# Will this change to a Trainium2 kernel pass its check?

The kernel runs 3 model parts in a row (internlm, longf, tinymoe) on the 8 cores of one Trainium2 chip. It is written with Tile and Bass and kept as a source tree under src/, which a build step joins into one file. The check builds it, runs it in the instruction-level simulator with the race detector on, and compares the outputs with a reference. The source before the change passes.

## The change

~~~diff
--- a/src/internlm/output.py
+++ b/src/internlm/output.py
@@ -5,13 +5,14 @@
 from src.common.types import CORES, ENGINE, F32, P
 from src.internlm.config import FAR_COLUMNS, OWN, QUERIES, READ, ROWS, SPOT, TILES
 HALVES = rows.columns(0, READ, READ // 2)
-def near_part(k, link, plan, i, engines=("act", "dve")):
-    part = plan.near_part.take()
+def near_part(k, plan, i, engines=("act", "dve")):
+    part = plan.shares[i] = plan.near_part.take()
     for columns, engine in zip(HALVES, engines):
         bank = (k.parts if i else k.far).take("share", [P, READ // 2], F32)
         chain(k.nc, bank[:], [(plan.mixed[i][:, g, :], plan.w_near[:, g, columns]) for g in range(QUERIES)])
         copy(k.nc, engine, part[:, columns], bank[:])
-    rows.scatter(link, plan.near_parts[i][:], part[:])
+def send_part(link, plan, i):
+    rows.scatter(link, plan.near_parts[i][:], plan.shares[i][:])
 def own_rows(plan, i):
     return plan.y_rows[(i - 1) * SPOT : (i - 1) * SPOT + ROWS, :] if i else plan.y_first[:]
 def sum_rows(k, plan, i):
--- a/src/internlm/plan.py
+++ b/src/internlm/plan.py
@@ -64,7 +64,7 @@
         self.small = s.ring("small", [P, 4, QUERIES], F32, 4, "attn1")
         self.mix = k.area(X_OWN, Y_ALL).ring("mix", [P, QUERIES, P], BF16, TILES, "attn1-attn2")
         self.scaled, self.flipped, self.projected, self.raws, self.heads = {}, {}, {}, {}, {}
-        self.scores, self.scored, self.weighted, self.mixed, self.far_sums = {}, {}, {}, {}, {}
+        self.scores, self.scored, self.weighted, self.mixed, self.shares, self.far_sums = {}, {}, {}, {}, {}, {}
     def angles_of(self, i):
         part = next(n for n, tiles in enumerate(ANGLE_PARTS) if i in tiles)
         return [t[:, i - ANGLE_PARTS[part][0], :] for t in self.angles[part]]
--- a/src/schedule.py
+++ b/src/schedule.py
@@ -84,7 +84,8 @@
             "flip_weights": lambda i, *engines: attention1.flip_weights(k, p, i, engines or ("dve", "act")),
             "score": lambda i: attention1.score_heads(k, p, i),
             "mix": lambda i: attention1.mix_values(k, p, i),
-            "near_part": lambda i, *engines: output1.near_part(k, self.link, p, i, engines or ("act", "dve")),
+            "near_part": lambda i, *engines: output1.near_part(k, p, i, engines or ("act", "dve")),
+            "send_part": lambda i: output1.send_part(self.link, p, i),
             "near_sum": lambda i: output1.near_sum(k, self.link, p, i),
             "heads": lambda i: output1.gather_heads(self.link, p, i),
             "far_out": lambda i: output1.project_far(k, p, i),
--- a/src/score.py
+++ b/src/score.py
@@ -30,6 +30,7 @@
 end_weights = step("end_weights")
 mix = step("mix")
 near_part = step("near_part")
+send_part = step("send_part")
 near_sum = step("near_sum")
 heads = step("heads")
 far_out = step("far_out")
@@ -77,37 +78,39 @@
 load_lift = step("load_lift")
 load_lower = step("load_lower")
 INTERNLM = (
-    spread_gain(), wake(20), scale(0), flip(0), stats(0), load_w_o(), load_biases(), load_rows(), load_lift(1, 0),
+    spread_gain(), wake(20), scale(0), flip(0), stats(0), load_w_o(), load_biases(), load_rows(),
     kv(0, 0), scale(1), flip(1), stats(1), kv(0, 1), raise_key(), turn_key(), scale(2), load_heads(), load_far(),
     kv(1, 0), kv(1, 1), flip_key(), flip(2), stats(2), q(1, 0), q(1, 1), scale(3), raise_heads(1), turn(1), kv(2, 0),
     flip(3), stats(3), kv(2, 1), flip_heads(1), q(2, 0), score(1), begin_weights(1), q(2, 1), raise_heads(2), end_weights(1), turn(2),
-    kv(3, 0), late_consts(), kv(3, 1), flip_weights(1), scale(4), q(3, 0), flip_heads(2), mix(1), q(3, 1), raise_heads(3),
-    score(2), begin_weights(2), turn(3), near_part(1, "act", "act"), square(4, 0), flip(4), flip_heads(3), end_weights(2), score(3),
-    near_consts(), flip_weights(2, "act", "act"), begin_weights(3), kv(4, 0), mix(2), kv(4, 1), end_weights(3), flip_weights(3), near_part(2),
-    square(4, 1), add_squares(4), mix(3), q(4, 0), near_part(3), q(4, 1), raise_heads(4), turn(4),
+    kv(3, 0), late_consts(), kv(3, 1), flip_weights(1), scale(4), q(3, 0), flip_heads(2), mix(1), heads(1), q(3, 1), raise_heads(3),
+    score(2), begin_weights(2), turn(3), near_part(1, "act", "act"), send_part(1), square(4, 0), flip(4), flip_heads(3), end_weights(2),
+    score(3), near_consts(), flip_weights(2, "act", "act"), begin_weights(3), kv(4, 0), mix(2), heads(2), kv(4, 1), end_weights(3),
+    flip_weights(3), near_part(2), send_part(2), square(4, 1), add_squares(4), mix(3), q(4, 0), near_part(3), send_part(3), q(4, 1),
+    raise_heads(4), turn(4),
 )
 CROSSING = (
-    near_sum(1), wake(10), near_sum(2), wake(10), near_sum(3), wake(10), mark_sent(1), load_lift(1, 1, after=1), load_lift(0, 1),
-    flip2(0), project2(0), flip2(1), project2(1), wake(4), flip2(2), project2(2, 1, 2), mark(2), hold_sends(2), heads(1),
+    near_sum(1), wake(10), near_sum(2), wake(10), near_sum(3), wake(10),
+    flip2(0), project2(0), flip2(1), project2(1), wake(4), flip2(2), mark(1), hold_sends(1), heads(3), load_lift(1, 0, after=1),
+    project2(2, 1, 2),
 )
 LONGF = (
-    near_attend(0), near_attend(1), near(0), wake(16), near_attend(2), near_attend(3), heads(2), mark_sent(3),
-    load_lift(0, 0, after=3), load_lower(0), load_small(),
+    near_attend(0), near_attend(1), near(0), wake(16), near_attend(2), near_attend(3), mark_sent(2),
+    load_lift(1, 1, after=2), load_lift(0), load_small(),
     flip_heads(4), score(4), project2(2, 0), q(0, 0), begin_weights(4), q(0, 1), raise_query(), flip_rows(),
-    near(1), far_out(1), near(2), near(3), far_copy(1), near(4), wake(8), near(5), near(6), heads(3),
+    near(1), far_out(1), near(2), near(3), far_copy(1), near(4), wake(8), near(5), near(6), mark_sent(3), load_lower(0, after=3),
     end_weights(4), far_out(2), far_copy(2), flip_weights(4), wake(8), mix(4),
-    near(7), near_part(4, "act", "act"), near(8), heads(4), mark_sent(4), load_lift(2, 1, after=4), load_lift(2, 0),
+    near(7), near_part(4, "act", "act"), near(8), send_part(4), mark_sent(4), load_lift(2, 1, after=4), load_lift(2, 0), heads(4),
     merge_gains(), turn_query(), far_out(3), far_copy(3), weigh2(0), flip_query(), wake(8),
 )
 TINYMOE = (
-    flip3(), keep3(), lift(0, 0), flip_weights2(0), mix2(0), weigh2(1), lift(0, 1), near_sum(4), score(0), lift(0, 2), begin_weights(0),
-    flip_weights2(1), mix2(1), lift(0, 3), end_weights(0), scales(), lift(1, 0), flip_weights(0), factors(), lift(1, 1), mix(0), heads(0),
-    gate(0), flip2(3), far_out(4), far_copy(4), project2(3), lift(1, 2), weigh2(2), lift(1, 3), weigh2(3), gate(1), flip_weights2(2),
-    flip_weights2(3), mix2(2), mix2(3), load_own(), links(0), own(0), near_part(0), load_lower(1), load_lift(3),
-    load_lower(2), far_out(0), far_copy(0), lift(2, 0), lift(2, 1),
-    spread_norm(0), spread_norm(1), first_sum(), lower(0), lift(2, 2), lift(2, 3), own(1), gate(2), lower(1), own(2), mark_sent(6),
-    load_lift(4, after=6), load_lower(3), load_lower(4), expert(3), own_lift(0), own_lift(1), own_lift(2),
+    flip3(), keep3(), lift(0, 0), lift(0, 1), flip_weights2(0), lift(0, 2), mix2(0), weigh2(1), lift(0, 3), near_sum(4), score(0), lift(1, 0),
+    begin_weights(0), flip_weights2(1), lift(1, 1), mix2(1), end_weights(0), scales(), lift(1, 2), flip_weights(0), factors(), lift(1, 3),
+    mix(0), heads(0), gate(0), flip2(3), lift(2, 0), gate(1), project2(3), lift(2, 1), weigh2(2), lift(2, 2), weigh2(3), lift(2, 3),
+    flip_weights2(2), far_out(4), far_copy(4), mix2(2), flip_weights2(3), mix2(3), load_own(), links(0), own(0), load_lower(1), load_lift(3),
+    load_lower(2), spread_norm(0), far_out(0), far_copy(0), near_part(0), send_part(0),
+    spread_norm(1), lower(0), gate(2), lower(1), own(1), expert(3), own(2), mark_sent(6), load_lift(4, after=6), load_lower(3), load_lower(4),
+    expert(4), own_lift(0), own_lift(1), own_lift(2), first_sum(),
     own_lower(0), own_lower(1), own_lower(2), own(3), own_lower(3), own_lower(4), own_lower(5), own(4), links(1), send_far(),
-    store_near(1, 2, 3, 4), store_far(), expert(4), own(5), lower(4), finish(0), own(6), own(7), finish(1), finish(2),
+    store_near(1, 2, 3, 4), store_far(), lower(4), own(5), finish(0), own(6), own(7), finish(1), finish(2),
 )
 
~~~

## Review

The diff splits near_part into near_part and send_part in src/internlm/output.py, and reorders heads, load_lift, mark and hold_sends in src/score.py. This look at the whole of output.py asks which tiles the scatter, near_sum and gather_heads use, and whether any later line depends on the scatter being inside near_part.

~~~text
$ cat -n src/internlm/output.py | sed -n '1,70p'
1	from src.common import rows
2	from src.common.evac import copy
3	from src.common.first import on_first
4	from src.common.pe import chain
5	from src.common.types import CORES, ENGINE, F32, P
6	from src.internlm.config import FAR_COLUMNS, OWN, QUERIES, READ, ROWS, SPOT, TILES
7	HALVES = rows.columns(0, READ, READ // 2)
8	def near_part(k, link, plan, i, engines=("act", "dve")):
9	    part = plan.near_part.take()
10	    for columns, engine in zip(HALVES, engines):
11	        bank = (k.parts if i else k.far).take("share", [P, READ // 2], F32)
12	        chain(k.nc, bank[:], [(plan.mixed[i][:, g, :], plan.w_near[:, g, columns]) for g in range(QUERIES)])
13	        copy(k.nc, engine, part[:, columns], bank[:])
14	    rows.scatter(link, plan.near_parts[i][:], part[:])
15	def own_rows(plan, i):
16	    return plan.y_rows[(i - 1) * SPOT : (i - 1) * SPOT + ROWS, :] if i else plan.y_first[:]
17	def sum_rows(k, plan, i):
18	    out, spot = own_rows(plan, i), slice((i - 1) * SPOT, (i - 1) * SPOT + ROWS) if i else slice(0, ROWS)
19	    mine = k.consts.ident[: OWN + ROWS, i * ROWS : (i + 1) * ROWS]
20	    for columns, engine in zip(HALVES, ("act", "dve")):
21	        bank = k.flips.take("sums", [P, READ // 2], F32)[spot, :]
22	        chain(k.nc, bank, [(mine, plan.x_rows[:, columns]), (k.consts.owners(), plan.near_parts[i][:, columns])])
23	        copy(k.nc, engine, out[:, columns], bank)
24	def near_sum(k, link, plan, i):
25	    sum_rows(k, plan, i)
26	    rows.gather(link, plan.y_near[i][:], own_rows(plan, i))
27	def gather_heads(link, plan, i):
28	    link.gather(plan.mix_all[i][:], plan.mixed[i][:], "R e g t -> S e R g t")
29	def own_far(plan, i):
30	    return plan.y_far[:, i * FAR_COLUMNS : (i + 1) * FAR_COLUMNS]
31	def project_far(k, plan, i):
32	    out = plan.far_sums[i] = k.far.take("far", [P, FAR_COLUMNS], F32)
33	    heads = [(plan.mix_all[i][:, r, g, :], plan.w_far[:, r, g, :]) for r in range(CORES) for g in range(QUERIES)]
34	    chain(k.nc, out[:], [(k.consts.ident[:], own_far(plan, i)), *heads])
35	def copy_far(k, plan, i):
36	    copy(k.nc, "act", own_far(plan, i), plan.far_sums[i][:])
37	def send_far(link, plan):
38	    pairs = [(lambda rank: plan.far[rank, :, :], plan.y_far[:]), (lambda rank: plan.first[rank, :, :], plan.y_first[:])]
39	    plan.landed = link.to_first([plan.far[:, :, :], plan.first[:, :, :]], pairs)
40	def store_near(k, plan, tiles):
41	    def store():
42	        for i in tiles:
43	            k.nc.sync.dma_start(out=k.outs[0][i * P : (i + 1) * P, 0:READ], in_=plan.y_near[i][:])
44	    on_first(k.tc, store)
45	def store_far(k, link, plan):
46	    out, far, queue = k.outs[0], plan.far[1:, :, :].rearrange("r p c -> p r c"), k.nc.sync
47	    def store():
48	        own = plan.y_far[:].rearrange("p (i c) -> p i c", i=TILES)
49	        queue.dma_start(out=out[:, READ : READ + FAR_COLUMNS].rearrange("(i p) c -> p i c", p=P), in_=own)
50	        queue.dma_start(out=out[0:ROWS, 0:READ], in_=plan.y_first[:])
51	        queue.dma_start(out=out[ROWS:P, 0:READ].rearrange("(r t) c -> r t c", t=ROWS), in_=plan.first[1:, :, :])
52	        for i in range(TILES):
53	            others = out[i * P : (i + 1) * P, READ + FAR_COLUMNS :].rearrange("t (r c) -> t r c", c=FAR_COLUMNS)
54	            queue.dma_start(out=others, in_=far[:, :, i * FAR_COLUMNS : (i + 1) * FAR_COLUMNS])
55	    link.collect([plan.landed], store, ENGINE.SP)
~~~

Lines 14 and 22 show that the scatter reads part and that sum_rows reads plan.near_parts[i]; the new send_part keeps that order before near_sum. From the src/schedule.py hunk, this look asks what mark, mark_sent, hold_sends, links and first_sum do with their arguments, since the diff moves or renumbers most of them.

~~~text
$ cat -n src/schedule.py | sed -n '25,104p'
25	from src.tinymoe.pipeline import Pipeline
26	from src.tinymoe.plan import Plan as Plan3
27	LATER_SENDS = 9
28	class Schedule:
29	    def __init__(self, k):
30	        self.k = k
31	        self.one, self.two, self.three = Plan1(k), Plan2(k), Plan3(k)
32	        self.links = ExitStack()
33	        self.link = self.mark = None
34	        self.steps = self.internlm() | self.longf() | self.tinymoe()
35	    def connect(self, outs, sends, stream=None, spare=0):
36	        self.links.close()
37	        self.link = self.links.enter_context(exchange(self.k.tc, outs, sends, stream, spare))
38	    def play(self, steps):
39	        for step in steps:
40	            self.mark = step.after
41	            self.steps[step.name](*step.numbers)
42	    def load(self, loads):
43	        self.k.stream.load(loads, self.mark)
44	    def begin(self):
45	        self.load(loads1.first_loads(self.k, self.one))
46	        self.core, self.pool_core = self.k.nc.sync.partition_id(), self.k.nc.gpsimd.partition_id()
47	        one, two = self.one, self.two
48	        near = [t for i in range(1, TILES1) for t in (one.near_parts[i], one.y_near[i])]
49	        arrivals = (*near, *one.mix_all, two.near_mix_all, two.near_parts, two.near_out_rows)
50	        self.connect([t[:] for t in arrivals], len(arrivals), spare=LATER_SENDS)
51	    def internlm(self):
52	        k, p = self.k, self.one
53	        def kv(i, c):
54	            if c == 0:
55	                qkv1.open_bank(k, p, i)
56	            qkv1.project(k, p, i, c, (1, 2), c == 0, (i, c) == (0, 1))
57	        def q(i, c):
58	            if (i, c) == (0, 0):
59	                qkv1.open_bank(k, p, i)
60	            qkv1.project(k, p, i, c, (0,), (i, c) == (0, 0), c == 1)
61	        return {
62	            "load_w_o": lambda: self.load(loads1.output_loads(k, p, self.core)),
63	            "load_far": lambda: self.load(loads1.far_loads(k, p, self.pool_core)),
64	            "stats": lambda i: tokens1.statistics(k, p, i, self.pool_core),
65	            "square": lambda i, half: tokens1.square_half(k, p, i, half),
66	            "add_squares": lambda i: tokens1.add_squares(k, p, i, self.pool_core),
67	            "flip": lambda i: tokens1.flip_tokens(k, p, i),
68	            "spread_gain": lambda: tokens1.spread_gain(k, p),
69	            "scale": lambda i: tokens1.scale_tokens(k, p, i),
70	            "kv": kv,
71	            "q": q,
72	            "raise_heads": lambda i: qkv1.scale_heads(k, p, i),
73	            "raise_key": lambda: qkv1.scale_heads(k, p, 0, qkv1.KEY),
74	            "raise_query": lambda: qkv1.scale_heads(k, p, 0, qkv1.QUERY),
75	            "turn": lambda i: qkv1.turn_heads(k, p, i),
76	            "turn_key": lambda: qkv1.turn_heads(k, p, 0, qkv1.KEY),
77	            "turn_query": lambda: qkv1.turn_heads(k, p, 0, qkv1.QUERY),
78	            "flip_key": lambda: qkv1.flip_heads(k, p, 0, qkv1.KEY),
79	            "flip_query": lambda: qkv1.flip_heads(k, p, 0, qkv1.QUERY),
80	            "flip_heads": lambda i: qkv1.flip_heads(k, p, i),
81	            "weigh": lambda i: attention1.weigh(k, p, i),
82	            "begin_weights": lambda i: attention1.begin_weights(k, p, i),
83	            "end_weights": lambda i: attention1.end_weights(k, p, i),
84	            "flip_weights": lambda i, *engines: attention1.flip_weights(k, p, i, engines or ("dve", "act")),
85	            "score": lambda i: attention1.score_heads(k, p, i),
86	            "mix": lambda i: attention1.mix_values(k, p, i),
87	            "near_part": lambda i, *engines: output1.near_part(k, self.link, p, i, engines or ("act", "dve")),
88	            "near_sum": lambda i: output1.near_sum(k, self.link, p, i),
89	            "heads": lambda i: output1.gather_heads(self.link, p, i),
90	            "far_out": lambda i: output1.project_far(k, p, i),
91	            "far_copy": lambda i: output1.copy_far(k, p, i),
92	            "first_sum": lambda: output1.sum_rows(k, p, 0),
93	            "send_far": lambda: output1.send_far(self.link, p),
94	            "store_near": lambda *tiles: output1.store_near(k, p, tiles),
95	            "store_far": lambda: output1.store_far(k, self.link, p),
96	        }
97	    def longf(self):
98	        k, p = self.k, self.two
99	        def own_links():
100	            self.connect([t[:] for t in (p.mix_all, p.midT_all, *p.parts, self.one.near_parts[0])], 5, "own")
101	        def last_links():
102	            arrivals = (p.midT_all[:], self.three.parts[:], self.three.y_all[:], self.one.far[:, :, :], self.one.first[:, :, :])
103	            self.connect(arrivals, 4, "last")
104	        group = attention2.near_group()
~~~

Lines 48 to 50 show one exchange for the near parts and y_near of the tiles from 1 on and for mix_all, and lines 42 and 43 show that a load passes self.mark to the stream; the definitions of mark_sent, hold_sends and links were not in those lines. This look, following the same file, asks what they do.

~~~text
$ cat -n src/schedule.py | sed -n '104,180p'
104	        group = attention2.near_group()
105	        tile = attention2.tile_group
106	        near_steps = (
107	            lambda: near.begin_projection(k, p, self.one),
108	            lambda: near.end_projection(k, p),
109	            lambda: near.norm_mid(k, p),
110	            lambda: near.flip_mid(k, p),
111	            lambda: near.lift(k, p),
112	            lambda: near.begin_lower(k, p),
113	            lambda: near.lower(k, self.link, p),
114	            lambda: near.sum_parts(k, p),
115	            lambda: near.norm_sums(k, self.link, p),
116	        )
117	        near_attention = (
118	            lambda: attention2.score_heads(k, p, group),
119	            lambda: attention2.soften(k, p, group),
120	            lambda: attention2.flip_weights(k, p, group),
121	            lambda: (attention2.mix_values(k, p, group, p.near_mix[:]), attention2.gather_near(self.link, p)),
122	        )
123	        own_steps = (
124	            lambda: attention2.scatter_own(self.link, p),
125	            lambda: own.project(k, p),
126	            lambda: own.gather_mid(k, self.link, p),
127	            lambda: own.scatter_parts(self.link, p, 0),
128	            lambda: own.scatter_parts(self.link, p, 1),
129	            lambda: own.add(k, p),
130	            lambda: own.finish(k, p),
131	            lambda: own.send(self.link, p),
132	        )
133	        return {
134	            "mark": lambda n: k.marks.pass_by(k.nc.tensor, n),
135	            "mark_sent": lambda n: k.marks.pass_by(k.nc.gpsimd, n),
136	            "hold_sends": lambda n: k.marks.hold_sends(n),
137	            "late_consts": lambda: k.consts.late(),
138	            "wake": lambda n: keep_warm(k.nc, k.flips.take("warm", [P, P], F32)[:], k.consts.ident[:], n),
139	            "warm": lambda n, bank=0: keep_warm(k.nc, k.arena.psum("warm", [P, 512], F32, bank)[:], p.w_o[:, 0, 0:512], 2 * n),
140	            "near_consts": lambda: near.constants(k, p),
141	            "flip_rows": lambda: params2.flip_rows(k, p),
142	            "spread_norm": lambda n: own.spread_norm(k, p, n),
143	            "flip2": lambda j: tokens2.flip_tokens(k, p, self.one, j),
144	            "project2": lambda j, *parts: qkv2.project(k, p, j, *parts or (qkv2.KEY, qkv2.QUERY, qkv2.VALUE)),
145	            "links": lambda n: (own_links, last_links)[n](),
146	            "load_heads": lambda: self.load(loads2.head_loads(k, p, self.pool_core)),
147	            "load_biases": lambda: self.load(loads2.bias_loads(k, p, self.core)),
148	            "load_rows": lambda: self.load(loads2.row_loads(k, p)),
149	            "load_own": lambda: loads2.load_own_rows(k, p, self.one),
150	            "weigh2": lambda j: attention2.weigh(k, p, tile(j)),
151	            "flip_weights2": lambda j: attention2.flip_weights(k, p, tile(j)),
152	            "mix2": lambda j: attention2.mix_values(k, p, tile(j), attention2.owned(p, j)),
153	            "near_attend": lambda n: near_attention[n](),
154	            "near": lambda n: near_steps[n](),
155	            "own": lambda n: own_steps[n](),
156	            "own_lift": lambda f: own.lift(k, p, f),
157	            "own_lower": lambda s: own.lower(k, p, s),
158	        }
159	    def tinymoe(self):
160	        k, p = self.k, self.three
161	        sums, hidden = {}, {}
162	        def lift(x, *quarters):
163	            for quarter in quarters or range(4):
164	                experts3.lift(k, p, x, quarter, sums.setdefault(x, []))
165	        def gate(x):
166	            hidden[x] = experts3.gate(k, p, x, sums[x])
167	        pipeline = Pipeline(k.tc)
168	        def step(x):
169	            hidden[x] = pipeline.step(k, p, x, hidden[x - 1], self.sums)
170	        def lower(x):
171	            if x == 0:
172	                self.sums = experts3.output_banks(k)
173	            experts3.lower(k, p, x, hidden[x], self.sums)
174	        last_steps = (
175	            lambda: (output3.partial(k, p, self.sums), output3.scatter(self.link, p)),
176	            lambda: output3.finish(k, self.link, p),
177	            lambda: self.link.collect(
178	                [self.two.landed, p.landed],
179	                lambda: (own.store_output(k, self.two), output3.store(k, p)),
180	                ENGINE.SP,
~~~

The diff's mark, mark_sent, hold_sends and after names are passed through the schedule, and play sets self.mark from step.after at line 40. This look asks which lines of src/ define and use these marks and the exchange with its spare sends.

~~~text
$ grep -rnE 'mark|hold|spare|def exchange|class Step|class Stream|near_part\b|mix_all|\.scatter\(|areas?\(' src
src/tinymoe/output.py:9:    link.scatter(plan.parts[:], plan.part[:], "R t (S c) -> S t R c")
src/tinymoe/plan.py:21:        s = k.area(WORK + 2048, WORK_END - 3296)
src/tinymoe/plan.py:28:        d = k.area(D + 3520, GATHERED)
src/tinymoe/plan.py:35:        self.hidden = k.area(D, D + 1536).ring("hidden3", [P, HIDDEN_STEPS, TOKENS], BF16, 2, "moe-moe2")
src/tinymoe/plan.py:36:        s = k.area(WORK_END - 160, WORK_END)
src/tinymoe/plan.py:40:        s = k.area(D + 28_672, D + 36_864)
src/score.py:2:class Step(NamedTuple):
src/score.py:32:near_part = step("near_part")
src/score.py:57:mark = step("mark")
src/score.py:58:mark_sent = step("mark_sent")
src/score.py:59:hold_sends = step("hold_sends")
src/score.py:85:    score(2), begin_weights(2), turn(3), near_part(1, "act", "act"), square(4, 0), flip(4), flip_heads(3), end_weights(2), score(3),
src/score.py:86:    near_consts(), flip_weights(2, "act", "act"), begin_weights(3), kv(4, 0), mix(2), kv(4, 1), end_weights(3), flip_weights(3), near_part(2),
src/score.py:87:    square(4, 1), add_squares(4), mix(3), q(4, 0), near_part(3), q(4, 1), raise_heads(4), turn(4),
src/score.py:90:    near_sum(1), wake(10), near_sum(2), wake(10), near_sum(3), wake(10), mark_sent(1), load_lift(1, 1, after=1), load_lift(0, 1),
src/score.py:91:    flip2(0), project2(0), flip2(1), project2(1), wake(4), flip2(2), project2(2, 1, 2), mark(2), hold_sends(2), heads(1),
src/score.py:94:    near_attend(0), near_attend(1), near(0), wake(16), near_attend(2), near_attend(3), heads(2), mark_sent(3),
src/score.py:99:    near(7), near_part(4, "act", "act"), near(8), heads(4), mark_sent(4), load_lift(2, 1, after=4), load_lift(2, 0),
src/score.py:106:    flip_weights2(3), mix2(2), mix2(3), load_own(), links(0), own(0), near_part(0), load_lower(1), load_lift(3),
src/score.py:108:    spread_norm(0), spread_norm(1), first_sum(), lower(0), lift(2, 2), lift(2, 3), own(1), gate(2), lower(1), own(2), mark_sent(6),
src/schedule.py:33:        self.link = self.mark = None
src/schedule.py:35:    def connect(self, outs, sends, stream=None, spare=0):
src/schedule.py:37:        self.link = self.links.enter_context(exchange(self.k.tc, outs, sends, stream, spare))
src/schedule.py:40:            self.mark = step.after
src/schedule.py:43:        self.k.stream.load(loads, self.mark)
src/schedule.py:49:        arrivals = (*near, *one.mix_all, two.near_mix_all, two.near_parts, two.near_out_rows)
src/schedule.py:50:        self.connect([t[:] for t in arrivals], len(arrivals), spare=LATER_SENDS)
src/schedule.py:87:            "near_part": lambda i, *engines: output1.near_part(k, self.link, p, i, engines or ("act", "dve")),
src/schedule.py:100:            self.connect([t[:] for t in (p.mix_all, p.midT_all, *p.parts, self.one.near_parts[0])], 5, "own")
src/schedule.py:134:            "mark": lambda n: k.marks.pass_by(k.nc.tensor, n),
src/schedule.py:135:            "mark_sent": lambda n: k.marks.pass_by(k.nc.gpsimd, n),
src/schedule.py:136:            "hold_sends": lambda n: k.marks.hold_sends(n),
src/schedule.py:175:            lambda: (output3.partial(k, p, self.sums), output3.scatter(self.link, p)),
src/internlm/output.py:8:def near_part(k, link, plan, i, engines=("act", "dve")):
src/internlm/output.py:9:    part = plan.near_part.take()
src/internlm/output.py:14:    rows.scatter(link, plan.near_parts[i][:], part[:])
src/internlm/output.py:28:    link.gather(plan.mix_all[i][:], plan.mixed[i][:], "R e g t -> S e R g t")
src/internlm/output.py:33:    heads = [(plan.mix_all[i][:, r, g, :], plan.w_far[:, r, g, :]) for r in range(CORES) for g in range(QUERIES)]
src/internlm/plan.py:24:        s, self.w = k.area(C + 20_480, C + 36_864), [[None] * len(WEIGHTS) for _ in range(CHUNKS)]
src/internlm/plan.py:30:        self.mix_all = [a.sbuf("mix_all", [P, CORES, QUERIES, P], BF16, GATHERED + 4096 * i, "load-crit2") for i in tiles]
(87 lines in all)
~~~

Lines 134 to 136 of src/schedule.py bind mark to the tensor engine, mark_sent to the gpsimd engine and hold_sends to k.marks. The previous list was cut at 40 lines. This look asks where pass_by, hold_sends and the stream's load are defined and where the marks and stream are made.

~~~text
$ grep -rnE 'def pass_by|def hold_sends|marks\b|def load|k\.stream|\.ring\(|\.recycle' src
src/tinymoe/plan.py:23:        self.gated = s.ring("gated", [P, HIDDEN_STEPS, TOKENS], F32, 2, "moe-moe2")
src/tinymoe/plan.py:24:        self.lifted = s.ring("lifted", [P, HIDDEN_STEPS, TOKENS], F32, 2, "moe-moe2")
src/tinymoe/plan.py:35:        self.hidden = k.area(D, D + 1536).ring("hidden3", [P, HIDDEN_STEPS, TOKENS], BF16, 2, "moe-moe2")
src/schedule.py:42:    def load(self, loads):
src/schedule.py:43:        self.k.stream.load(loads, self.mark)
src/schedule.py:134:            "mark": lambda n: k.marks.pass_by(k.nc.tensor, n),
src/schedule.py:135:            "mark_sent": lambda n: k.marks.pass_by(k.nc.gpsimd, n),
src/schedule.py:136:            "hold_sends": lambda n: k.marks.hold_sends(n),
src/internlm/plan.py:37:        self.near_part = s.ring("near_part", [P, READ], BF16, 2, "attn1-attn2")
src/internlm/plan.py:57:        self.raw = s.ring("raw", [P, TURNED, HEAD], BF16, 1, "attn1")
src/internlm/plan.py:58:        self.qk = s.ring("qk", [P, TURNED, HEAD], BF16, 1, "attn1")
src/internlm/plan.py:59:        self.part = s.ring("part", [P, 2, TURNED, HEAD], BF16, 1, "attn1")
src/internlm/plan.py:62:        self.weights = s.ring("weights", [P, TILES, P], BF16, 2, "attn1")
src/internlm/plan.py:63:        self.weightsT = s.ring("weightsT", [P, TILES, QUERIES, P], BF16, 1, "attn1")
src/internlm/plan.py:64:        self.small = s.ring("small", [P, 4, QUERIES], F32, 4, "attn1")
src/internlm/plan.py:65:        self.mix = k.area(X_OWN, Y_ALL).ring("mix", [P, QUERIES, P], BF16, TILES, "attn1-attn2")
src/common/stream.py:11:    def __init__(self, tc, marks, ring=12, soft=3):
src/common/stream.py:12:        self.tc, self.nc, self.marks, self.count = tc, tc.nc, marks, 0
src/common/stream.py:15:    def load(self, loads, mark=None):
src/common/stream.py:21:                    self.marks.hold(getattr(self.nc, group[0][1].queue), mark)
src/common/order.py:4:    def pass_by(self, engine, n):
src/common/order.py:9:    def hold_sends(self, n):
src/common/program.py:11:        self.marks = Marks(tc)
src/common/program.py:12:        self.stream = Stream(tc, self.marks)
src/longf/plan.py:21:        self.weights = s.ring("weights2", [P, 3, P], BF16, 4, "attn2-crit2")
src/longf/plan.py:22:        self.weightsT = s.ring("weights2T", [P, 3, P], BF16, 4, "attn2-crit2")
src/longf/plan.py:23:        self.small = s.ring("small2", [P, 4, HEADS], F32, 4, "attn2-crit2")
src/longf/plan.py:34:        self.xT = s.ring("x2T", [P, STEPS, P], BF16, 2, "attn2-crit2")
src/longf/plan.py:42:        self.near_wide = s.ring("near_wide", [NEAR, WIDTH], BF16, 1, "crit2")
src/longf/plan.py:52:        self.scratch = s.ring("scratch2", [P, 24], F32, 2, "crit2-ffn2")
src/longf/loads.py:27:def load_own_rows(k, plan, before):
src/build.py:158:def load(name):
~~~

The list points to src/common/program.py lines 11 and 12 for the marks and the stream, to src/common/order.py for pass_by, and to src/internlm/plan.py line 37, where near_part has two buffers. From line 11 on, this look asks how the PSUM rings k.parts, k.far and k.flips of output.py lines 11, 21 and 32 are laid out, and with how many slots.

~~~text
$ cat -n src/common/program.py | sed -n '1,60p'
1	from src.common.arena import END, SMALL, Area, Arena, Banks
2	from src.common.consts import Consts
3	from src.common.order import Marks
4	from src.common.stream import Stream
5	CONSTANTS_END = SMALL + 1376
6	class Program:
7	    def __init__(self, tc, ins, outs, stack):
8	        self.tc, self.nc, self.ins, self.outs = tc, tc.nc, ins, outs
9	        self.arena = Arena(tc, stack)
10	        self.consts = Consts(self.nc, Area(self.arena, SMALL, CONSTANTS_END))
11	        self.marks = Marks(tc)
12	        self.stream = Stream(tc, self.marks)
13	        self.flips = Banks(self.arena, [0, 1])
14	        self.spread = Banks(self.arena, [2, 3, 4, 5])
15	        self.pairs = Banks(self.arena, [2, 3])
16	        self.wide = Banks(self.arena, [4, 5, 0, 1], width=2)
17	        self.turns = Banks(self.arena, [5, 4])
18	        self.mixes = Banks(self.arena, [5])
19	        self.heads = Banks(self.arena, [7, 6])
20	        self.parts = Banks(self.arena, [4, 5])
21	        self.far = Banks(self.arena, [6, 7])
22	        self.near = Banks(self.arena, [2, 3])
23	        self.scores = Banks(self.arena, [4, 5, 0, 1, 0, 1, 0, 1, 0, 1])
24	        self.sums = Banks(self.arena, [6, 7])
25	        self.lifts = Banks(self.arena, [2, 3, 4, 5])
26	        self.lone = Banks(self.arena, [0])
27	        self.own = Banks(self.arena, [0, 4, 5])
28	    def area(self, start=CONSTANTS_END, end=END):
29	        return Area(self.arena, start, end)
~~~

The second listing of src/schedule.py shows lines 164 and 166 calling experts3.lift and experts3.gate, and the diff puts lift(2, 0) ahead of gate(1) for the first time. This look asks which PSUM banks lift takes, which instructions of gate free them, and which banks output_banks takes before lower(0).

~~~text
$ cat -n src/tinymoe/experts.py | sed -n '1,75p'
1	from src.common.pe import chain
2	from src.common.types import ALU, F32, FN, P
3	from src.tinymoe.config import BANK_COLUMNS, EXPERTS, HIDDEN_STEPS, SOURCE_WIDTH, STEPS, TOKENS, WIDTH
4	from src.tinymoe.tokens import ORDER
5	def lift_banks(k, count=2):
6	    return [k.lifts.take("lift", [P, HIDDEN_STEPS, TOKENS], F32) for _ in range(count)]
7	def lift_matrix(k, plan, w, bank, steps):
8	    for f in steps:
9	        last = chain(k.nc, bank[:, f, :], [(w[:, s, f * P : (f + 1) * P], plan.hT[:, s, :]) for s in ORDER])
10	    return last
11	def lift(k, plan, x, quarter, sums):
12	    which, half = divmod(quarter, 2)
13	    if half == 0:
14	        sums += lift_banks(k, 1)
15	    lift_matrix(k, plan, (plan.gate, plan.up)[which][x], sums[which], (2 * half, 2 * half + 1))
16	def gate(k, plan, x, sums):
17	    nc = k.nc
18	    gated, lifted, hidden = plan.gated.take(), plan.lifted.take(), plan.hidden.take()
19	    wide = [P, HIDDEN_STEPS, TOKENS]
20	    nc.vector.tensor_tensor(gated[:], sums[0][:], plan.root[:].unsqueeze(1).to_broadcast(wide), ALU.mult)
21	    nc.scalar.activation(gated[:], gated[:], FN.Silu)
22	    nc.vector.tensor_tensor(lifted[:], sums[1][:], plan.factor[:, x, :].unsqueeze(1).to_broadcast(wide), ALU.mult)
23	    nc.vector.tensor_tensor(hidden[:], gated[:], lifted[:], ALU.mult)
24	    return hidden
25	def lower(k, plan, x, hidden, sums):
26	    if x == EXPERTS - 1:
27	        for c, bank in enumerate(sums):
28	            residual(k, plan, c, bank)
29	    for c, bank in enumerate(sums):
30	        for f in range(HIDDEN_STEPS):
31	            columns = plan.down[x][:, f, c * BANK_COLUMNS : (c + 1) * BANK_COLUMNS]
32	            first, last = (x, f) == (0, 0), (x, f) == (EXPERTS - 1, HIDDEN_STEPS - 1)
33	            end = k.nc.tensor.matmul(bank[:], lhsT=hidden[:, f, :], rhs=columns, start=first, stop=last, skip_group_check=True)
34	    return end
35	def residual(k, plan, c, bank):
36	    for at in range(0, BANK_COLUMNS, 2 * P):
37	        s = (c * BANK_COLUMNS + at) // (2 * P) % (SOURCE_WIDTH // (2 * P))
38	        for b in range(2):
39	            out = bank[:, at + b : at + 2 * P : 2]
40	            k.nc.tensor.matmul(out, lhsT=plan.yT[:, 2 * s + b, :], rhs=k.consts.eighth[:], start=False, stop=False, skip_group_check=True)
41	def output_banks(k):
42	    return [k.arena.psum("down3", [TOKENS, BANK_COLUMNS], F32, bank) for bank in (1, 6, 7)][: WIDTH // BANK_COLUMNS]
~~~

Line 42 of src/tinymoe/experts.py puts down3 in bank 1, and program.py line 13 gives k.flips banks 0 and 1; the diff moves first_sum, which takes k.flips twice, behind lower(0). Gate frees lift banks at lines 20 and 22. From arena.psum at line 42, this look asks how psum and Banks.take in src/common/arena.py place a tile and release the earlier one in that bank.

~~~text
$ grep -rnE . src/common/arena.py
1:from math import prod
2:from src.common.types import BYTES
3:SLOT = 36_864
4:A, B, C, D = (n * SLOT for n in range(4))
5:SMALL = 4 * SLOT
6:END = 212_800
7:BANK = 2048
8:PHASES = ("load", "attn1", "proj1", "attn2", "crit2", "ffn2", "moe", "moe2", "out")
9:def size_of(shape, dtype):
10:    return -(-prod(shape[1:]) * BYTES[dtype] // 32) * 32
11:class Arena:
12:    def __init__(self, tc, stack):
13:        self.pool = stack.enter_context(tc.sbuf_pool(name="arena", bufs=1))
14:        self.banks = stack.enter_context(tc.psum_pool(name="banks", bufs=1))
15:        self.spots = []
16:        self.count = 0
17:    def fresh(self, name):
18:        self.count += 1
19:        return f"{name}_{self.count}"
20:    def claim(self, name, at, size, life):
21:        first, last = (PHASES.index(x) for x in (life.split("-") * 2)[:2])
22:        assert at % 32 == 0 and at + size <= END, (name, at, size)
23:        for other, lo, hi, since, until in self.spots:
24:            clash = at < hi and lo < at + size and first <= until and since <= last
25:            assert not clash, f"{name} and {other} share bytes"
26:        self.spots.append((name, at, at + size, first, last))
27:    def put(self, name, shape, dtype, at):
28:        label = self.fresh(name)
29:        return self.pool.tile(list(shape), dtype, name=label, tag=label, offset=at)
30:    def sbuf(self, name, shape, dtype, at, life):
31:        self.claim(name, at, size_of(shape, dtype), life)
32:        return self.put(name, shape, dtype, at)
33:    def psum(self, name, shape, dtype, bank):
34:        assert bank + -(-prod(shape[1:]) * BYTES[dtype] // BANK) <= 8, name
35:        label = self.fresh(name)
36:        return self.banks.tile(list(shape), dtype, name=label, tag=label, offset=bank * BANK)
37:class Area:
38:    def __init__(self, arena, start, end):
39:        self.arena, self.at, self.end = arena, start, end
40:    def _room(self, name, shape, dtype, count=1):
(64 lines in all)
~~~

Experts.py line 42 and program.py line 13 both name bank 1, and no rule that frees a bank is in the arena lines printed so far. This look asks how src/tinymoe/config.py sets WIDTH and BANK_COLUMNS for line 42, and which steps take k.flips, k.own, k.lone or psum.

~~~text
$ grep -rnE 'BANK_COLUMNS|^WIDTH|\.flips\b|\.own\.take|\.lone\b|\.psum\(|\.sums\b|lifts\b' src
src/tinymoe/tokens.py:19:        bank = k.flips.take("flip", [P, SOURCE_STEPS // 2, TOKENS], BF16)
src/tinymoe/tokens.py:32:    total = k.sums.take("squares", [TOKENS, 1], F32)
src/tinymoe/tokens.py:43:    root = k.sums.take("root", [P, TOKENS], F32)
src/tinymoe/tokens.py:46:    factor = k.sums.take("factor", [P, EXPERTS, TOKENS], F32)
src/tinymoe/experts.py:3:from src.tinymoe.config import BANK_COLUMNS, EXPERTS, HIDDEN_STEPS, SOURCE_WIDTH, STEPS, TOKENS, WIDTH
src/tinymoe/experts.py:6:    return [k.lifts.take("lift", [P, HIDDEN_STEPS, TOKENS], F32) for _ in range(count)]
src/tinymoe/experts.py:31:            columns = plan.down[x][:, f, c * BANK_COLUMNS : (c + 1) * BANK_COLUMNS]
src/tinymoe/experts.py:36:    for at in range(0, BANK_COLUMNS, 2 * P):
src/tinymoe/experts.py:37:        s = (c * BANK_COLUMNS + at) // (2 * P) % (SOURCE_WIDTH // (2 * P))
src/tinymoe/experts.py:42:    return [k.arena.psum("down3", [TOKENS, BANK_COLUMNS], F32, bank) for bank in (1, 6, 7)][: WIDTH // BANK_COLUMNS]
src/tinymoe/config.py:2:WIDTH = 1536
src/tinymoe/config.py:9:BANK_COLUMNS = 512
src/tinymoe/output.py:4:from src.tinymoe.config import BANK_COLUMNS
src/tinymoe/output.py:7:        copy(k.nc, "act", plan.part[:, c * BANK_COLUMNS : (c + 1) * BANK_COLUMNS], bank[:])
src/schedule.py:138:            "wake": lambda n: keep_warm(k.nc, k.flips.take("warm", [P, P], F32)[:], k.consts.ident[:], n),
src/schedule.py:139:            "warm": lambda n, bank=0: keep_warm(k.nc, k.arena.psum("warm", [P, 512], F32, bank)[:], p.w_o[:, 0, 0:512], 2 * n),
src/schedule.py:169:            hidden[x] = pipeline.step(k, p, x, hidden[x - 1], self.sums)
src/schedule.py:172:                self.sums = experts3.output_banks(k)
src/schedule.py:173:            experts3.lower(k, p, x, hidden[x], self.sums)
src/schedule.py:175:            lambda: (output3.partial(k, p, self.sums), output3.scatter(self.link, p)),
src/internlm/tokens.py:34:        bank = k.flips.take("flip", [P, HALF, P], BF16)
src/internlm/config.py:3:WIDTH = 2048
src/internlm/output.py:21:        bank = k.flips.take("sums", [P, READ // 2], F32)[spot, :]
src/internlm/attention.py:34:        bank = (k.flips if i in LATER else k.turns).take("turn", [P, count, P], BF16)
src/internlm/attention.py:39:    out = (k.sums if i in LATER else k.mixes).take("mix", [HEAD, QUERIES, P], F32)
src/internlm/qkv.py:42:    bank = k.flips.take("flip", [P, len(heads), P], BF16)
src/common/arena.py:55:        return self.arena.psum(name, shape, dtype, bank)
src/common/program.py:13:        self.flips = Banks(self.arena, [0, 1])
src/common/program.py:24:        self.sums = Banks(self.arena, [6, 7])
src/common/program.py:25:        self.lifts = Banks(self.arena, [2, 3, 4, 5])
src/common/program.py:26:        self.lone = Banks(self.arena, [0])
src/longf/params.py:8:    bank = k.flips.take("flip", [P, BLOCKS, 8], BF16)
src/longf/tokens.py:11:        bank, mine = k.flips.take("flip", [P, half, P], BF16), slice(h * half, (h + 1) * half)
src/longf/config.py:2:WIDTH = 768
src/longf/near.py:41:        bank = k.flips.take("flip", [P, STEPS // 2, NEAR], BF16)
src/longf/near.py:48:    bank = k.sums.take("near_hidden", [P, HIDDEN_STEPS, NEAR], F32)
src/longf/own.py:10:    out = k.lone.take("out2", [P, HALF], F32)
src/longf/own.py:19:    bank = k.lone.take("flip", [P, BLOCKS, P], BF16)
src/longf/own.py:28:    out = k.sums.take("spread", [P, HALF], F32)
src/longf/own.py:34:    bank = k.own.take("hidden2", [P, TOKENS], F32)
(45 lines in all)
~~~

The lists give WIDTH 1536 and BANK_COLUMNS 512, so down3 has banks 1, 6 and 7. Arena.psum at arena.py line 36 places a pool tile at bank times 2048. The arena lines shown give no release. From that tile call with an offset, this look asks how docs/ describes overlapping tiles, their release, and waits that form a cycle.

~~~text
$ grep -rnE 'overlap|offset=|releas|deadlock|cycle|still in use|last use' docs
(library or docs, not printed)
~~~

The docs lines returned did not state the rule for overlapping tiles; docs/SKILL.md line 167 points to a section on tiles placed with an offset. Following the pool's offset argument from arena.py line 36, this look asks which lines of lib/concourse state what a tile placed over a live tile waits for, and who raises an error.

~~~text
$ grep -rnE '[Dd]eadlock|overlap-kill|released tile|after (its )?release|used after|overlapping tile|[Oo]verlap.*(offset|tile)|offset.*overlap|[Tt]ile.*(stale|evict|overwritten)' lib/concourse
(library or docs, not printed)
~~~

The lib/concourse grep pointed to the deadlock functions of tile_scheduler.py, and the lines returned gave no rule for offset tiles. Following docs/SKILL.md line 167, this look asks what docs/ says of an explicit offset and of older tiles on the same bytes.

~~~text
$ grep -rnE 'tile\(.*offset|[Ee]xplicit offset|(older|earlier|old|previous) tile|same bytes|placed (tile|by offset)|[Tt]ile.*last (use|reader|access)|slot.*(releas|wait)' docs
(library or docs, not printed)
~~~

The docs lines show that trainium-docs/programming-models/02-tile.md, line 48, says that tiles placed by offset may overlap, and that the first write of a tile is held until earlier-written tiles on its bytes have been used for the last time; line 62 names a deadlock for a related case. How a use of the earlier tile that comes later in the program is treated was not shown. This asks whether first_sum behind lower(0) stops the build on bank 1.

## Verdict

1. The change splits near_part and send_part, moves heads, loads, marks and lifts, and moves first_sum from before lower(0) to after expert(4) and own_lift(2), with lower(4) still to come.
2. Before: sum_rows (output.py 17-23) took its two k.flips banks, 0 and 1 (program.py 13), and copied them out before lower(0) called output_banks (schedule.py 171-172), whose down3 tiles lie in banks 1, 6 and 7 (experts.py 42; WIDTH 1536 over BANK_COLUMNS 512 gives three).
3. Now: lower(0) starts the sums in bank 1, and lower(4) and partial (schedule.py 175) still use them. Between these, first_sum makes two flips tiles, one per half (output.py 20-21), so one lies in bank 1 whatever the parity. The first matmul into that tile must wait for down3's users, yet lower(4)'s matmuls stand behind it on the tensor engine.
4. For tiles placed by offset, Tile holds a tile's first write until earlier-written tiles on its bytes have been used for the last time (02-tile.md 48), so the risk that weighs most likely ends as a cycle the build refuses; that lower keeps its place behind first_sum in the scheduler is likely, not read.
5. Lifts: banks 2 to 5 (program.py 25); gate(0) reads the two of expert 0 (experts.py 20, 22) before lift(2, 0) and lift(2, 2) take one bank each (13, 14): likely closed, though the rotation was not printed.
6. Send order: near_parts is scattered before near_sum in each tile's new order. The near_part ring has two buffers (plan.py 37). Marks, hold_sends, stream counts and heads' earlier gathers were not opened and remain open, with less weight.

Forecast: deadlock.

## The check

~~~text
tile_stack_internlm_longf_tinymoe.py: 40 modules, 1610 lines
E   concourse.bass_interp.DeadlockException: Deadlock detected!
E   Tile sums_386_2662 (needed by I-2663, InstMatmult from src/common/pe.py:6) is waiting for a slot of tag 'sums_386' (without tag= or offset=, a tile's tag is its name) of pool 'banks' (bufs=1); live tiles on the bytes of that tag's free slots: down3_363_2272.
E   If tiles on the same bytes must be live at the same time, give one of them other bytes, for example with offset= or a larger ring window.
Core 0 deadlocked waiting for tile slot sums_386_2662 (space=PSUM, bytes=262144, tag=Some("sums_386_banks_100")) in I-2663
(cores stuck: [0]; every core's waits and its program are in check.log)
1 failed
~~~

## Finding the cause

The check answered that the build stops: tile sums_386 of first_sum waits for bytes held by live tile down3_363. With down3 left in banks 1, 6 and 7, a cure that keeps first_sum at this place has to give it other banks. From the k.lone and k.own lines printed for src/longf/own.py, this look asks which banks own_lift, own_lower and the later own steps take and when they are read out.

~~~text
$ cat -n src/longf/own.py | sed -n '1,80p'
1	from src.common.evac import copy
2	from src.common.norms import add_parts, scale_and_shift, standardize_pairs
3	from src.common.pe import chain, cut, flip
4	from src.common.types import ALU, BF16, CORES, F32, FN, P
5	from src.longf.config import EPS, HALF, HIDDEN_STEPS, NORMS, OWN, ROW_DOWN, ROW_NORMS, ROW_O, ROWS, ROWS_A_TILE, STEPS, TILES, TOKENS, WORKERS
6	from src.longf.params import norm_of, up_bias
7	BLOCKS = HALF // P
8	LAST = ("g_m", "b_m")
9	def project(k, plan):
10	    out = k.lone.take("out2", [P, HALF], F32)
11	    k.nc.tensor.matmul(out[:], lhsT=k.consts.ident[:], rhs=plan.x_own[:], start=True, stop=False, skip_group_check=True)
12	    pairs = [(k.consts.row(ROW_O, ROWS, OWN), plan.rows[:]), *((plan.mix_all[:, r, :], plan.w_o[:, r, :]) for r in range(WORKERS))]
13	    for n, (lhsT, w) in enumerate(pairs):
14	        for h in range(2):
15	            columns, last = w[:, h * HALF : (h + 1) * HALF], n == len(pairs) - 1
16	            k.nc.tensor.matmul(out[h * OWN : (h + 1) * OWN, :], lhsT=lhsT, rhs=columns, start=False, stop=last, skip_group_check=True)
17	    standardize_pairs(k.nc, plan.wide[:], out[:], EPS, plan.scratch.take(), k.consts.half[:])
18	def gather_mid(k, link, plan):
19	    bank = k.lone.take("flip", [P, BLOCKS, P], BF16)
20	    flip(k.nc, bank, cut(plan.wide[:]), k.consts.ident)
21	    for s in range(STEPS):
22	        h, b = divmod(s, BLOCKS)
23	        gain, bias = norm_of(plan, "a", s)
24	        scale_and_shift(k.nc, ("dve", "act")[h], plan.midT[:, s, :], bank[:, b, h * OWN : (h + 1) * OWN], gain, bias)
25	    link.gather(plan.midT_all[:], plan.midT[:], "R p s t -> S p R s t")
26	    k.nc.vector.tensor_single_scalar(plan.eighth[:], plan.params[:, 0:STEPS, ROW_DOWN], 1.0 / CORES, ALU.mult)
27	def spread_norm(k, plan, n):
28	    out = k.sums.take("spread", [P, HALF], F32)
29	    for h in range(2):
30	        row = k.consts.row(ROW_NORMS + NORMS.index(LAST[n]), ROWS, OWN)
31	        chain(k.nc, out[h * OWN : (h + 1) * OWN, :], [(row, plan.rows[:, h * HALF : (h + 1) * HALF])])
32	    copy(k.nc, "act", plan.norms[:, n, :], out[:])
33	def lift(k, plan, f):
34	    bank = k.own.take("hidden2", [P, TOKENS], F32)
35	    chain(k.nc, bank[:], [(plan.w_up[:, s, f * P : (f + 1) * P], plan.midT_all[:, :, s, :]) for s in range(STEPS)])
36	    k.nc.scalar.activation(plan.hidden[:, f, :], bank[:], FN.Gelu_apprx_tanh, bias=up_bias(plan, f))
37	def lower(k, plan, s):
38	    bank = k.own.take("down2", [P, TOKENS], F32)
39	    chain(k.nc, bank[:], [(plan.w_down[:, f, s * P : (s + 1) * P], plan.hidden[:, f, :]) for f in range(HIDDEN_STEPS)])
40	    sums, bias = bank[:].rearrange("p (r t) -> p r t", t=OWN), plan.eighth[:, s : s + 1]
41	    part = plan.part[s // BLOCKS][:, :, s % BLOCKS, :]
42	    if s % 2:
43	        k.nc.scalar.activation(part, sums, FN.Identity, bias=bias)
44	    else:
45	        k.nc.vector.tensor_scalar_add(part, sums, bias)
46	def scatter_parts(link, plan, h):
47	    link.scatter(plan.parts[h][:], plan.part[h][:].rearrange("p r s t -> p r (s t)"), "R p S c -> S p R c")
48	def add(k, plan):
49	    for h in range(2):
50	        out = plan.total[:, h * BLOCKS : (h + 1) * BLOCKS, :].rearrange("p s t -> p (s t)")
51	        add_parts(k.nc, out, plan.parts[h][:])
52	def finish(k, plan):
53	    bank = k.lone.take("rows", [P, BLOCKS, P], F32)
54	    for s in range(STEPS):
55	        h, b = divmod(s, BLOCKS)
56	        pairs = [(t[:, s, :], k.consts.ident[:]) for t in (plan.midT, plan.total)]
57	        chain(k.nc, bank[h * OWN : (h + 1) * OWN, b, :], pairs)
58	    standardize_pairs(k.nc, plan.wide[:], bank[:].rearrange("p b c -> p (b c)"), EPS, plan.scratch.take(), k.consts.half[:])
59	    for out, op, n in ((plan.wide, ALU.mult, 0), (plan.y, ALU.add, 1)):
60	        k.nc.vector.tensor_tensor(out[:], plan.wide[:], plan.norms[:, n, :], op)
61	def send(link, plan):
62	    y = plan.y[:].rearrange("p (s t) -> p s t", s=STEPS)
63	    plan.landed = link.to_first([plan.midT_all[:]], [(lambda rank: plan.midT_all[:, rank], y)])
64	def store_output(k, plan):
65	    tiles = k.outs[1][:, :].rearrange("(j r t) (h c) -> h j t r c", j=TILES, t=ROWS_A_TILE, h=2)
66	    for h, queue in enumerate((k.nc.scalar, k.nc.sync)):
67	        for j in range(TILES):
68	            at = h * OWN + j * ROWS_A_TILE
69	            mine = slice(at, at + ROWS_A_TILE)
70	            queue.dma_start(out=tiles[h, j][:, 0, :], in_=plan.y[mine, :])
71	            queue.dma_start(out=tiles[h, j][:, 1:, :], in_=plan.midT_all[mine, 1:].rearrange("p r s t -> p r (s t)"))
~~~

The deadlock message names sums_386 and down3_363, which by the code meet in bank 1, and experts.py lifts use banks 2 to 5, so banks 2 and 3 are candidates for first_sum. Src/schedule.py line 169 calls pipeline.step for expert(3) and expert(4), which precede first_sum in the diff. This look asks how that step takes its lift banks and when it reads them out.

~~~text
$ cat -n src/tinymoe/pipeline.py | sed -n '1,60p'
1	from src.common.types import ALU, FN, P
2	from src.tinymoe.config import HIDDEN_STEPS, TOKENS
3	from src.tinymoe.experts import lift_banks, lift_matrix, lower
4	WIDE = [P, HIDDEN_STEPS, TOKENS]
5	class Pipeline:
6	    def __init__(self, tc):
7	        self.lifted, self.scaled, self.opened, self.closed, self.lowered = (
8	            tc.alloc_semaphore(f"expert_{name}") for name in ("lifted", "scaled", "opened", "closed", "lowered")
9	        )
10	    def step(self, k, plan, x, before, sums):
11	        nc = k.nc
12	        banks, gated, lifted, hidden = lift_banks(k), plan.gated.take(), plan.lifted.take(), plan.hidden.take()
13	        matrices = (plan.gate[x], plan.up[x])
14	        done = {
15	            (self.lifted, 2): list(matrices),
16	            (self.scaled, 2): [*banks, plan.root, plan.factor],
17	            (self.opened, 1): [],
18	            (self.closed, 1): [gated, lifted, hidden],
19	            (self.lowered, 1): [plan.down[x - 1], before, *sums, plan.hT],
20	        }
21	        with k.tc.tile_critical(name=f"expert_{x}", done=done):
22	            for w, bank in zip(matrices, banks):
23	                lift_matrix(k, plan, w, bank, range(HIDDEN_STEPS)).then_inc(self.lifted, 1)
24	            lower(k, plan, x - 1, before, sums).then_inc(self.lowered, 1)
25	            self._open(nc, plan, x, banks, gated, lifted, hidden)
26	        return hidden
27	    def _open(self, nc, plan, x, banks, gated, lifted, hidden):
28	        root, factor = (t.unsqueeze(1).to_broadcast(WIDE) for t in (plan.root[:], plan.factor[:, x, :]))
29	        nc.vector.wait_ge(self.lifted, 1)
30	        nc.vector.tensor_tensor(gated[:], banks[0][:], root, ALU.mult).then_inc(self.scaled, 1)
31	        nc.scalar.wait_ge(self.scaled, 1)
32	        nc.scalar.activation(gated[:], gated[:], FN.Silu).then_inc(self.opened, 1)
33	        nc.vector.wait_ge(self.lifted, 2)
34	        nc.vector.tensor_tensor(lifted[:], banks[1][:], factor, ALU.mult).then_inc(self.scaled, 1)
35	        nc.vector.wait_ge(self.scaled, 2)
36	        nc.vector.wait_ge(self.opened, 1)
37	        nc.vector.tensor_tensor(hidden[:], gated[:], lifted[:], ALU.mult).then_inc(self.closed, 1)
~~~

The check passed its verdict on bank 1, and the rotation rule of Banks was not among the lines printed, since the first arena output ended at line 40. From program.py line 22, which builds k.near on banks 2 and 3, this look asks which lines of src/ take k.near, k.pairs, k.spread or k.lifts.

~~~text
$ grep -rnE 'k\.(near|pairs|spread|wide|own|lone|lifts)\b|class Banks|def take|self\.turn|next\(self' src
src/tinymoe/experts.py:6:    return [k.lifts.take("lift", [P, HIDDEN_STEPS, TOKENS], F32) for _ in range(count)]
src/internlm/tokens.py:11:        columns, bank = slice(n * size, (n + 1) * size), k.spread.take("gain", [P, size], F32)
src/internlm/attention.py:9:    ring = (k.pairs if i else k.parts) if i < BANK_TILES else k.wide
src/common/arena.py:45:    def take(self, name, shape, dtype, life):
src/common/arena.py:49:class Banks:
src/common/arena.py:51:        self.arena, self.places, self.turn = arena, banks[::width], 0
src/common/arena.py:52:    def take(self, name, shape, dtype):
src/common/arena.py:53:        bank = self.places[self.turn % len(self.places)]
src/common/arena.py:54:        self.turn += 1
src/common/arena.py:58:        self.arena, self.name, self.shape, self.dtype, self.at, self.count, self.turn = arena, name, list(shape), dtype, at, count, 0
src/common/arena.py:61:    def take(self):
src/common/arena.py:62:        at = self.at + self.size * (self.turn % self.count)
src/common/arena.py:63:        self.turn += 1
src/common/stream.py:17:            group = [(next(self.soft if load.queue == "gpsimd" else self.hard), load) for load in group]
src/common/program.py:17:        self.turns = Banks(self.arena, [5, 4])
src/longf/near.py:21:    return [k.near.take(name, [count, HALF], F32) for _ in range(2)]
src/longf/own.py:10:    out = k.lone.take("out2", [P, HALF], F32)
src/longf/own.py:19:    bank = k.lone.take("flip", [P, BLOCKS, P], BF16)
src/longf/own.py:34:    bank = k.own.take("hidden2", [P, TOKENS], F32)
src/longf/own.py:38:    bank = k.own.take("down2", [P, TOKENS], F32)
src/longf/own.py:53:    bank = k.lone.take("rows", [P, BLOCKS, P], F32)
~~~

The message shows that the build was refused with a stop at sums_386, and check.log holds the whole dump of waits. This look asks which lines of check.log name sums, down3 or hidden2 tiles, so that any second blocked tile beside bank 1 is seen.

~~~text
$ grep -rnE 'sums_38|down3|hidden2|waiting for|live tiles' check.log
2:Core 0, ins I-2664, InstMatmult from src/common/pe.py:6 deadlocked waiting for instruction I-2663, InstMatmult from src/common/pe.py:6 to start in instruction I-2664
3:Core 0, ins I-2665, InstTensorCopy from src/common/evac.py:6 deadlocked waiting for instruction I-2664, InstMatmult from src/common/pe.py:6 to complete in instruction I-2665
4:Core 0, ins I-2667, InstMatmult from src/common/pe.py:6 deadlocked waiting for instruction I-2664, InstMatmult from src/common/pe.py:6 to start in instruction I-2667
5:Core 0, ins I-2668, InstMatmult from src/common/pe.py:6 deadlocked waiting for instruction I-2667, InstMatmult from src/common/pe.py:6 to start in instruction I-2668
6:Core 0, ins I-2669, InstMatmult from src/common/pe.py:6 deadlocked waiting for instruction I-2668, InstMatmult from src/common/pe.py:6 to start in instruction I-2669
7:Core 0, ins I-2670, InstTensorScalarPtr from src/longf/own.py:45 deadlocked waiting for instruction I-2669, InstMatmult from src/common/pe.py:6 to complete in instruction I-2670
8:Core 0, ins I-2670, InstTensorScalarPtr from src/longf/own.py:45 deadlocked waiting for instruction I-2665, InstTensorCopy from src/common/evac.py:6 to start in instruction I-2670
9:Core 0, ins I-2672, InstMatmult from src/common/pe.py:6 deadlocked waiting for instruction I-2669, InstMatmult from src/common/pe.py:6 to start in instruction I-2672
10:Core 0, ins I-2673, InstMatmult from src/common/pe.py:6 deadlocked waiting for instruction I-2672, InstMatmult from src/common/pe.py:6 to start in instruction I-2673
11:Core 0, ins I-2674, InstMatmult from src/common/pe.py:6 deadlocked waiting for instruction I-2673, InstMatmult from src/common/pe.py:6 to start in instruction I-2674
12:Core 0, ins I-2675, InstActivation from src/longf/own.py:43 deadlocked waiting for instruction I-2674, InstMatmult from src/common/pe.py:6 to complete in instruction I-2675
13:Core 0, ins I-2677, InstMatmult from src/common/pe.py:6 deadlocked waiting for instruction I-2674, InstMatmult from src/common/pe.py:6 to start in instruction I-2677
14:Core 0, ins I-2678, InstMatmult from src/common/pe.py:6 deadlocked waiting for instruction I-2677, InstMatmult from src/common/pe.py:6 to start in instruction I-2678
15:Core 0, ins I-2679, InstMatmult from src/common/pe.py:6 deadlocked waiting for instruction I-2678, InstMatmult from src/common/pe.py:6 to start in instruction I-2679
16:Core 0, ins I-2680, InstTensorScalarPtr from src/longf/own.py:45 deadlocked waiting for instruction I-2679, InstMatmult from src/common/pe.py:6 to complete in instruction I-2680
17:Core 0, ins I-2680, InstTensorScalarPtr from src/longf/own.py:45 deadlocked waiting for instruction I-2670, InstTensorScalarPtr from src/longf/own.py:45 to start in instruction I-2680
18:Core 0, ins I-2681, InstRemoteDMABroadcastHostgenTriggerAnt from src/common/exchange.py:10 deadlocked waiting for instruction I-2670, InstTensorScalarPtr from src/longf/own.py:45 to complete in instruction I-2681
[cut]
~~~

The last result answered that the printed lines of check.log name no second held tile; it was cut. Pipeline.py line 12 takes two lift banks per expert and lines 30 and 34 read them; Banks rotate at arena.py lines 53 and 54. This patch asks whether banks 2 and 3 let first_sum stay behind expert(4).

The message names sums_386, a tile of sum_rows, waiting for bytes held by the live tile down3_363. The diff moved first_sum in TINYMOE behind lower(0), which opens the down3 tiles in banks 1, 6 and 7 (experts.py line 42). They stay live until lower(4) and partial. The two takes from k.flips at output.py line 21 cover banks 0 and 1, so one meets bank 1. Its matmul waits for down3, whose later matmuls stand behind it. The lifts rotate over banks 2 to 5, two for each expert, so expert(4) likely has banks 2 and 3, read out at pipeline.py lines 30 and 34. After it, own_lift and own_lower use banks 0, 4 and 5.

~~~diff
--- a/src/internlm/output.py
+++ b/src/internlm/output.py
@@ -19,7 +19,7 @@
     out, spot = own_rows(plan, i), slice((i - 1) * SPOT, (i - 1) * SPOT + ROWS) if i else slice(0, ROWS)
     mine = k.consts.ident[: OWN + ROWS, i * ROWS : (i + 1) * ROWS]
     for columns, engine in zip(HALVES, ("act", "dve")):
-        bank = k.flips.take("sums", [P, READ // 2], F32)[spot, :]
+        bank = (k.flips if i else k.near).take("sums", [P, READ // 2], F32)[spot, :]
         chain(k.nc, bank, [(mine, plan.x_rows[:, columns]), (k.consts.owners(), plan.near_parts[i][:, columns])])
         copy(k.nc, engine, out[:, columns], bank)
 def near_sum(k, link, plan, i):
~~~

The build should no longer stop at the sums tile, since banks 2 and 3 are free once expert(4) has read its lifts. The kernel likely passes with first_sum at its new late place. The remaining risk lies in the moved sends and marks, which were not opened.

~~~text
tile_stack_internlm_longf_tinymoe.py: 40 modules, 1610 lines
Relative error of output 0 in the simulator: 3.739e-03
Relative error of output 1 in the simulator: 7.063e-03
Relative error of output 2 in the simulator: 8.013e-03
1 passed
~~~

## Why

The change moves first_sum in TINYMOE (src/score.py) from before lower(0) to between expert(4) and lower(4). Lower(0) opens the down3 tiles in banks 1, 6 and 7 (src/tinymoe/experts.py, line 42); lower(4) and partial still use them. sum_rows took two tiles from k.flips, banks 0 and 1, so one fell on bank 1. By 02-tile.md, line 48, the first write of a tile placed with offset= is held until earlier-written tiles on its bytes have been used for the last time; here that use came after first_sum. The build stopped with sums_386 waiting for bytes of the live down3_363. With only tile 0's banks changed to k.near, 2 and 3, the check passed.

In these runs, first_sum on banks 0 and 1 held ahead of lower(0) and failed between lower(0) and lower(4), where banks 2 and 3 held.

Read before the verdict: src/internlm/output.py:1-70, src/schedule.py:25-104, src/schedule.py:104-180, src/common/program.py:1-60, src/tinymoe/experts.py:1-75.
